# Will this change to a Trainium2 kernel pass its check?

The kernel runs 3 model parts in a row (gemma1b, dsv2, olmo1) on the 8 cores of one Trainium2 chip. It is written with Tile and Bass and kept as a source tree under src/, which a build step joins into one file. The check builds it, runs it in the instruction-level simulator with the race detector on, and compares the outputs with a reference. The source before the change passes.

## The change

~~~diff
--- a/src/dsv2/layer.py
+++ b/src/dsv2/layer.py
@@ -20,10 +20,14 @@
 def folding(env, m, w, tiles):
     freed = {}
     return (w, m.wtmp, env.c.gain), lambda s, i: [fold(env.nc, s, m, env.c, w, k, freed) for k in tiles(i)]
-def pack_q(env, m):
+def fold_q(env, m, tiles):
+    nc = env.nc
+    uses, work = folding(env, m, m.wq, lambda i: tiles)
+    with env.lanes.section("dsv2.fold_q", list(uses)) as s:
+        work(s, 0)
     with env.lanes.section("dsv2.pack", [m.wq, m.wqr]) as s:
         q = m.wq[:, :G, :].rearrange("p k (h e) -> p k h e", h=2)[:, :, :, 128:192]
-        s.pool.up(env.nc.gpsimd.tensor_copy(m.wqr[:].rearrange("p k (h e) -> p k h e", h=2), q))
+        s.pool.up(nc.gpsimd.tensor_copy(m.wqr[:].rearrange("p k (h e) -> p k h e", h=2), q))
 def pack_kv(env, m):
     with env.lanes.section("dsv2.pack", [m.wkv, m.wkr]) as s:
         kv = m.wkv[:, :G, 512:576].unsqueeze(2).to_broadcast([128, G, 2, 64])
--- a/src/schedule.py
+++ b/src/schedule.py
@@ -105,8 +105,7 @@
         more = d_layer.attention_loads(env, d)
         stream.batch(lifts[0])
         d_layer.pack_kv(env, d)
-        g_ffn.lift_piece(env, g, 0, 4, other=d_layer.folding(env, d, d.wq, lambda i: ((0, 1), (2, 3), (4, 5), (6, 7, 8))[i]))
-        d_layer.pack_q(env, d)
+        g_ffn.lift_piece(env, g, 0, 4, other=d_layer.folding(env, d, d.wq, lambda i: [i]))
         nc.scalar.preload_act_table_set(LOG_EXP)
         g_fold.run(env, g, False, d.y0a)
         r.gather(2, d.y0a[:, :FOLDED, :])
@@ -116,11 +115,12 @@
         stream.sent(env.lanes, [g.pause])
         stream.gate()
         stream.run((more["w_o"], *([load] for load in lifts[1:3])))
+        d_layer.fold_q(env, d, range(4, 9))
         nc.scalar.preload_act_table_set(GELU)
         g_ffn.lift_piece(env, g, 4, 7, banks=(3, 4, 0))
         d_ffn.prepare(env, d.up1)
         d_ffn.prepare_lower(env, d)
-        stream.run(([lifts[3]], d_layer.lower_loads(env, d)[0]))
+        stream.batch(lifts[3])
         nc.scalar.preload_act_table_set(LOG_EXP)
         d_queries.squares(env, d)
         d_queries.products(env, d, 0)
@@ -153,7 +153,7 @@
 def dsv2_ffn(env, d, g, o):
     stream = env.stream
     stream.gate()
-    stream.batch(*d_layer.lower_loads(env, d)[1])
+    stream.run(d_layer.lower_loads(env, d))
     more = o_layer.loads(env, o)
     stream.run((more["k"][:2], more["k"][2:]))
     env.nc.scalar.preload_act_table_set(LOG_EXP)
~~~

## Review

The diff moves part of the folding of m.wq out of lift_piece into a new section after stream.run, and shifts lower_loads to one later stream.run. This read opens src/schedule.py around the hunks: in which order do loads, sections, gates and other readers stand there?

~~~text
$ cat -n src/schedule.py | sed -n '85,164p'
85	        r.gather(5, g.h2c[:])
86	        stream.sent(env.lanes, [g.pause, g.pause, g.pause])
87	        setup.fill_rest(nc, env.lanes, env.arena, env.c, t)
88	def gemma_ffn(env, g, d):
89	    stream = env.stream
90	    stream.gate()
91	    down0, down1 = g_layer.lower_loads(env, g)
92	    more = d_layer.attention_loads(env, d)
93	    stream.run((down0, [more["w_kv"]], down1, [more["w_q"]], [more["w_lift"]]))
94	    d_ffn.prepare(env, d.gate0, d.gate1, d.up0)
95	    d_keys.prepare(env, d)
96	    g_ffn.first(env, g, d_layer.folding(env, d, d.wkv, lambda i: [i] if i < 5 else range(5, 9) if i == 8 else []))
97	def dsv2_attention(env, d, g, o):
98	    nc, tc, stream = env.nc, env.tc, env.stream
99	    lifts = d_layer.lift_loads(env, d)
100	    with Round(tc, [g.sumsa0[:], g.sumsa1[:], d.yall0[:], d.yall1[:], d.latall[:]]) as r:
101	        r.scatter(0, g.parta0[:])
102	        r.scatter(1, g.parta1[:])
103	        stream.sent(env.lanes)
104	        stream.gate()
105	        more = d_layer.attention_loads(env, d)
106	        stream.batch(lifts[0])
107	        d_layer.pack_kv(env, d)
108	        g_ffn.lift_piece(env, g, 0, 4, other=d_layer.folding(env, d, d.wq, lambda i: ((0, 1), (2, 3), (4, 5), (6, 7, 8))[i]))
109	        d_layer.pack_q(env, d)
110	        nc.scalar.preload_act_table_set(LOG_EXP)
111	        g_fold.run(env, g, False, d.y0a)
112	        r.gather(2, d.y0a[:, :FOLDED, :])
113	        r.gather(3, d.y0a[:, FOLDED:, :])
114	        d_latent.run(env, d)
115	        r.gather(4, d.lat[:])
116	        stream.sent(env.lanes, [g.pause])
117	        stream.gate()
118	        stream.run((more["w_o"], *([load] for load in lifts[1:3])))
119	        nc.scalar.preload_act_table_set(GELU)
120	        g_ffn.lift_piece(env, g, 4, 7, banks=(3, 4, 0))
121	        d_ffn.prepare(env, d.up1)
122	        d_ffn.prepare_lower(env, d)
123	        stream.run(([lifts[3]], d_layer.lower_loads(env, d)[0]))
124	        nc.scalar.preload_act_table_set(LOG_EXP)
125	        d_queries.squares(env, d)
126	        d_queries.products(env, d, 0)
127	        d_keys.rotary(env, d)
128	        d_queries.products(env, d, 1)
129	        d_queries.turn(env, d)
130	        d_keys.run(env, d)
131	    env.nc.gpsimd.tensor_copy(env.c.y0t[:, :, :OWN], d.y0a[:])
132	    d_scores.run(env, d)
133	def dsv2_out(env, d, g, o):
134	    stream = env.stream
135	    with Round(env.tc, [d.sumsx[:], d.sums0[:], d.sums1[:], d.hall2a[:], d.hall2b0[:], d.hall2b1[:], g.sumsb[:]]) as r:
136	        d_mix.start(env, d)
137	        r.scatter(0, d.partx[:])
138	        d_mix.products(env, d, 0)
139	        r.scatter(1, d.part0[:])
140	        d_mix.products(env, d, 1)
141	        r.scatter(2, d.part1[:])
142	        g_ffn.lower_piece(env, g, 0, 3)
143	        d_attn_out.run(env, d, False)
144	        r.gather(3, d.h2a[:])
145	        g_ffn.lower_piece(env, g, 3, 9)
146	        r.scatter(6, g.partb[:])
147	        d_attn_out.run(env, d, True)
148	        r.gather(4, d.h2b0[:])
149	        r.gather(5, d.h2b1[:])
150	        stream.sent(env.lanes, [g.pause, g.pause, g.pause])
151	        env.nc.scalar.preload_act_table_set(SILU)
152	        d_ffn.lift(env, d)
153	def dsv2_ffn(env, d, g, o):
154	    stream = env.stream
155	    stream.gate()
156	    stream.batch(*d_layer.lower_loads(env, d)[1])
157	    more = o_layer.loads(env, o)
158	    stream.run((more["k"][:2], more["k"][2:]))
159	    env.nc.scalar.preload_act_table_set(LOG_EXP)
160	    g_fold.start(env, g, True)
161	    d_ffn.pack_more(env, d)
162	    g_fold.finish(env, g, True, env.c.y0t)
163	    env.nc.scalar.preload_act_table_set(SILU)
164	    d_ffn.lift_piece(env, d, 0, 3, split=SPLIT)
~~~

schedule.py printed the old order: folding of d.wq in lift_piece at line 108, lower_loads(env, d)[0] at 123 and [1] at 156. This read opens src/dsv2/layer.py, which the diff edits: what do folding, lower_loads, lift_loads and attention_loads return, and which tiles and orders do they set?

~~~text
$ cat -n src/dsv2/layer.py | sed -n '1,80p'
1	from src.common.consts import ACT, ALU, gain
2	from src.common.stream import pieces
3	from src.dsv2.config import GEMMA_TILES as G, TILES
4	def rows(env, name):
5	    return env.ins["dsv2_" + name].rearrange("(k p) n -> p k n", p=128)
6	def attention_loads(env, m):
7	    loads = {name: (w, rows(env, name)) for w, name in ((m.wkv, "w_kv"), (m.wq, "w_q"), (m.lift, "w_lift"))}
8	    loads["w_o"] = pieces(m.wo, rows(env, "w_o"), (1,))
9	    return loads
10	def fold(nc, s, m, c, w, k, freed):
11	    g = lambda k: gain(c, "dsv2_g_a")[:, k : k + 1]
12	    if k + G < TILES:
13	        term = m.wtmp[:, k % 2, : w.shape[2]]
14	        if k - 2 in freed:
15	            nc.scalar.wait_ge(s.dve.sem, freed[k - 2])
16	        nc.vector.wait_ge(s.act.sem, s.act.up(nc.scalar.activation(term, w[:, k + G, :], ACT.Copy, scale=g(k + G))))
17	        freed[k] = s.dve.up(nc.vector.scalar_tensor_tensor(w[:, k, :], w[:, k, :], g(k), term, ALU.mult, ALU.add))
18	    else:
19	        freed[k] = s.dve.up(nc.vector.tensor_scalar(w[:, k, :], w[:, k, :], g(k), None, ALU.mult))
20	def folding(env, m, w, tiles):
21	    freed = {}
22	    return (w, m.wtmp, env.c.gain), lambda s, i: [fold(env.nc, s, m, env.c, w, k, freed) for k in tiles(i)]
23	def pack_q(env, m):
24	    with env.lanes.section("dsv2.pack", [m.wq, m.wqr]) as s:
25	        q = m.wq[:, :G, :].rearrange("p k (h e) -> p k h e", h=2)[:, :, :, 128:192]
26	        s.pool.up(env.nc.gpsimd.tensor_copy(m.wqr[:].rearrange("p k (h e) -> p k h e", h=2), q))
27	def pack_kv(env, m):
28	    with env.lanes.section("dsv2.pack", [m.wkv, m.wkr]) as s:
29	        kv = m.wkv[:, :G, 512:576].unsqueeze(2).to_broadcast([128, G, 2, 64])
30	        s.pool.up(env.nc.gpsimd.tensor_copy(m.wkr[:].rearrange("p k (r e) -> p k r e", r=2), kv))
31	def lift_loads(env, m):
32	    out = []
33	    for name, tensors in (("w_gate", (m.gate0, m.gate1)), ("w_up", (m.up0, m.up1))):
34	        for i, t in enumerate(tensors):
35	            out.append((t, rows(env, name)[:, 8 * i : 8 * i + 8, :], t[:, : 8 * 684].rearrange("p (k n) -> p k n", k=8)))
36	    return out
37	def lower_loads(env, m):
38	    out = []
39	    for i, t in enumerate((m.down0, m.down1)):
40	        down = env.ins["dsv2_w_down"][:, 1024 * i : 1024 * i + 1024]
41	        out.append([(t, down[:640, :].rearrange("(k p) n -> p k n", p=128), t[:, :5, :]), (t, down[640:, :], t[:44, 5, :])])
42	    return out
~~~

layer.py showed that folding uses w, m.wtmp and the gain with a fresh freed dictionary per call, and pack_q copies m.wq to m.wqr. Lifetimes of wq, wtmp and wqr come next, since the diff lengthens wtmp past gate1 and up0 loads. This read of src/dsv2/plan.py follows the file's name beside layer.py: where do these tiles lie?

~~~text
$ cat -n src/dsv2/plan.py | sed -n '1,70p'
1	from src.common.arena import BF16, CONST, F32, WEIGHT as W, WORK as A
2	TABLE = {
3	    "wkv": (W + 69312, [128, 16, 576], BF16),
4	    "wq": (W + 87744, [128, 16, 384], BF16),
5	    "wqr": (W + 100032, [128, 9, 128], BF16),
6	    "lift": (W + 104128, [128, 4, 512], BF16),
7	    "wo": (W + 108224, [128, 2, 2048], BF16),
8	    "gate0": (W + 116480, [128, 5568], BF16),
9	    "gate1": (W + 127616, [128, 5568], BF16),
10	    "up0": (W, [128, 5568], BF16),
11	    "up1": (W + 11136, [128, 5568], BF16),
12	    "down0": (W + 22272, [128, 6, 1024], BF16),
13	    "down1": (W + 34560, [128, 6, 1024], BF16),
14	    "wkr": (A + 25152, [128, 9, 128], BF16),
15	    "wtmp": (A + 39712, [128, 2, 576], F32),
16	    "y0a": (CONST + 5536, [128, 9, 32], BF16),
17	    "yall0": (W + 138752, [128, 8, 5, 32], BF16),
18	    "yall1": (W + 141312, [128, 8, 4, 32], BF16),
19	    "sqall": (W + 143360, [128, 9, 256], BF16),
20	    "rsq": (A + 53952, [128, 2], F32),
21	    "xga": (A + 13280, [128, 16, 6], F32),
22	    "xgb": (A + 13664, [128, 16, 26], F32),
23	    "sq": (A + 15328, [128, 9, 32], BF16),
24	    "sqa": (A + 15328, [128, 16, 6], BF16),
25	    "sqb": (A + 15520, [128, 16, 26], BF16),
26	    "lv": (A + 13280, [128, 4, 256], BF16),
27	    "rs": (A + 17376, [128, 32], F32),
28	    "lat": (A + 17504, [128, 5, 32], BF16),
29	    "latg": (A + 17824, [128, 4, 32], F32),
30	    "lsq": (A + 18336, [128, 4, 32], BF16),
31	    "lrs": (A + 18592, [128, 32], F32),
32	    "mixa": (A + 18720, [128, 2, 48], BF16),
33	    "mixb": (A + 18912, [128, 2, 208], BF16),
34	    "latall": (A + 29920, [128, 8, 5, 32], BF16),
35	    "q": (A + 32480, [128, 3, 256], BF16),
36	    "kn": (A + 34016, [128, 2, 256], BF16),
37	    "kr": (A + 16352, [128, 2, 256], BF16),
38	    "v": (A + 36064, [128, 2, 256], BF16),
39	    "t": (A + 47008, [128, 2, 256], F32),
40	    "kt": (A + 20736, [128, 2, 256], F32),
41	    "sm": (W + 146944, [128, 4, 256], F32),
42	    "st": (A + 53888, [128, 16], F32),
43	    "p": (W + 138752, [128, 4, 256], BF16),
44	    "inv": (W + 140800, [128, 2, 256], F32),
45	    "pt": (W + 144896, [128, 2, 2, 256], BF16),
46	    "partx": (A + 37088, [128, 8, 16, 6], BF16),
47	    "part0": (A + 38624, [128, 8, 8, 26], BF16),
48	    "part1": (A + 41952, [128, 8, 8, 26], BF16),
49	    "sumsx": (A + 22848, [128, 8, 16, 6], BF16),
50	    "sums0": (A + 24384, [128, 8, 8, 26], BF16),
51	    "sums1": (A + 27712, [128, 8, 8, 26], BF16),
52	    "x1": (A + 32480, [128, 16, 32], F32),
53	    "h2a": (A + 16352, [128, 16, 6], BF16),
54	    "h2b0": (A + 16544, [128, 8, 26], BF16),
55	    "h2b1": (A + 16960, [128, 8, 26], BF16),
56	    "hall2a": (A + 3328, [128, 8, 16, 6], BF16),
57	    "hall2b0": (A + 4864, [128, 8, 8, 26], BF16),
58	    "hall2b1": (A + 8192, [128, 8, 8, 26], BF16),
59	    "ha": (A + 17504, [128, 16, 48], BF16),
60	    "hb0": (A + 37088, [128, 8, 208], BF16),
61	    "hb1": (A + 40416, [128, 8, 208], BF16),
62	    "act": (A + 34560, [128, 3, 208], F32),
63	    "hida": (A + 19744, [128, 6, 48], BF16),
64	    "hidb": (A, [128, 6, 208], BF16),
65	    "parta": (A + 23232, [128, 8, 16, 6], BF16),
66	    "sumsa": (A + 24768, [128, 8, 16, 6], BF16),
67	    "partb0": (A + 37920, [128, 8, 8, 26], BF16),
68	    "partb1": (A + 41248, [128, 8, 8, 26], BF16),
69	    "sumsb0": (A + 44576, [128, 8, 8, 26], BF16),
70	    "sumsb1": (A + 47904, [128, 8, 8, 26], BF16),
~~~

The dsv2 table placed wtmp at A + 39712 with 128 by 2 by 576 F32, wq at W + 87744, down0 at W + 22272 and down1 at W + 34560. Gemma tiles live in parallel (g in the schedule's hunks), so this read of src/gemma1b/plan.py asks: which gemma tiles share the bytes of wtmp?

~~~text
$ cat -n src/gemma1b/plan.py | sed -n '1,70p'
1	from src.common.arena import BF16, CONST, F32, WEIGHT as W, WORK as A
2	TABLE = {
3	    "wk": (W, [128, 9, 256], BF16),
4	    "wv": (W + 4608, [128, 9, 256], BF16),
5	    "wq": (W + 9216, [128, 9, 256], BF16),
6	    "wo": (W + 13824, [128, 2, 1152], BF16),
7	    "gate": (W + 22080, [128, 9, 864], BF16),
8	    "up0": (W + 37632, [128, 7, 864], BF16),
9	    "up1": (W + 49728, [128, 2, 864], BF16),
10	    "down0": (W + 53184, [128, 7, 640], BF16),
11	    "down1": (W + 62144, [128, 7, 512], BF16),
12	    "xo": (A, [128, 1152], BF16),
13	    "xt": (A + 2304, [128, 9, 48], F32),
14	    "sq": (A + 4032, [128, 9, 48], BF16),
15	    "xg": (A + 4896, [128, 9, 48], F32),
16	    "rs": (A + 49600, [128, 48], F32),
17	    "kprod": (A + 6624, [128, 4, 48], F32),
18	    "ksq": (A + 7392, [128, 2, 48], BF16),
19	    "krs": (A + 7584, [128, 48], F32),
20	    "kvo": (A + 7776, [128, 4, 48], BF16),
21	    "kvall": (A + 8160, [128, 8, 4, 48], BF16),
22	    "xgo": (A + 11232, [128, 9, 48], BF16),
23	    "xq": (W + 69312, [128, 2, 1152], BF16),
24	    "sqq": (W + 73920, [128, 9, 192], BF16),
25	    "xgq": (A + 20544, [128, 9, 192], BF16),
26	    "vt": (A + 47008, [128, 2, 384], BF16),
27	    "v": (A + 43168, [128, 3, 256], BF16),
28	    "qprod": (A + 15168, [128, 4, 192], F32),
29	    "qsq": (A + 18240, [128, 2, 192], BF16),
30	    "rq": (A + 19008, [128, 2], F32),
31	    "rs2": (A + 19072, [128, 48], F32),
32	    "pause": (W + 79744, [128, 1024], BF16),
33	    "qt": (A + 19776, [128, 2, 192], BF16),
34	    "sm": (A + 20544, [128, 2, 384], F32),
35	    "p": (A + 23616, [128, 2, 384], BF16),
36	    "inv": (A + 25152, [128, 192], F32),
37	    "qraw": (A + 25920, [128, 2, 192], F32),
38	    "kraw": (A + 27456, [128, 2, 48], F32),
39	    "pt": (A + 28224, [128, 3, 192], BF16),
40	    "st": (A + 29376, [128, 16], F32),
41	    "mix": (A + 29440, [128, 2, 192], BF16),
42	    "yhead0": (A + 15168, [128, 8, 5, 24], BF16),
43	    "yhead1": (A + 17088, [128, 8, 4, 24], BF16),
44	    "ysums0": (A + 49792, [128, 8, 5, 24], BF16),
45	    "ysums1": (A + 51712, [128, 8, 4, 24], BF16),
46	    "t": (A + 30208, [128, 9, 48], F32),
47	    "h20": (A + 31936, [128, 5, 32], BF16),
48	    "h21": (A + 32256, [128, 4, 32], BF16),
49	    "h2c": (A + 32512, [128, 9, 16], BF16),
50	    "x1": (A + 45280, [128, 9, 32], F32),
51	    "x1b": (CONST + 1920, [128, 9, 16], F32),
52	    "hall0": (A + 32800, [128, 8, 5, 32], BF16),
53	    "hall1": (A + 35360, [128, 8, 4, 32], BF16),
54	    "hallc": (A + 37408, [128, 8, 9, 16], BF16),
55	    "act": (A, [128, 3, 256], F32),
56	    "hida": (A + 3072, [128, 7, 256], BF16),
57	    "hidb": (A + 52096, [128, 7, 128], BF16),
58	    "parta0": (A + 6912, [128, 8, 5, 32], BF16),
59	    "parta1": (A + 9472, [128, 8, 4, 32], BF16),
60	    "partb": (A, [128, 8, 9, 16], BF16),
61	    "sumsa0": (A + 20544, [128, 8, 5, 32], BF16),
62	    "sumsa1": (A + 23104, [128, 8, 4, 32], BF16),
63	    "sumsb": (A + 49792, [128, 8, 9, 16], BF16),
64	    "fold": (A + 11520, [128, 9, 32], F32),
65	    "fsq": (A + 12672, [128, 9, 32], BF16),
66	    "nat": (A + 20736, [128, 1152], BF16),
67	}
~~~

The gemma table showed hallc ending at A + 39712 and x1 starting at A + 45280; the gemma v entry at A + 43168 does fall in wtmp's range, and its lifetime remains to be read. The diff changes stream.run and stream.batch calls, so this grep asks: where are these methods, sections and lower-half readers?

~~~text
$ grep -rnE 'def (run|batch|gate|sent|pieces|section|prepare_lower|lift_piece)\b|stream\.(run|batch|gate|sent)|d\.wq|m\.wq|wqr|wtmp|[gm]\.v\b|m\.down[01]|class ' src
src/olmo1/mix.py:4:def run(env, m):
src/olmo1/mix.py:6:    with env.lanes.section("olmo.mix", [m.v, m.pt, m.vt, m.t, m.inv, m.mix, b[4], b[5]]) as s:
src/olmo1/mix.py:11:                last = nc.tensor.matmul(both(b[5][:, :PAIRS])[:, :, q], m.v[:, cached(q) + j, :], both(m.pt[:, j, :])[:, :, q], start=j == 0, stop=j == 1)
src/olmo1/layer.py:9:        "qkv": [(m.wq, rows("w_q")), (m.wk, rows("w_k")), (m.wv, rows("w_v"))],
src/olmo1/layer.py:10:        "v": [(m.v, cache("v_past"), wide(m.v))],
src/olmo1/cache.py:4:def run(env, m, chunk):
src/olmo1/token.py:3:def run(env, m):
src/olmo1/token.py:5:    uses = [m.hall, m.wq, m.wk, m.wv, m.qk, m.turned, m.qr, m.vt, m.prod, c.turn64, c.gain, *b[:3]]
src/olmo1/token.py:8:        for i, w in enumerate((m.wq, m.wk, m.wv)):
src/gemma1b/mix.py:4:def run(env, m):
src/gemma1b/mix.py:6:    with env.lanes.section("gemma.mix", [m.v, m.pt, m.inv, m.mix, m.wo, m.yhead0, m.yhead1, env.c.ones, *b]) as s:
src/gemma1b/mix.py:13:                last = nc.tensor.matmul(b[part][:, :Q], m.v[:, i, 128 * part : 128 * part + 128], m.pt[:, i, :], start=i == 0, stop=i == 2)
src/gemma1b/queries.py:4:def run(env, m):
src/gemma1b/queries.py:6:    uses = [m.xgq, m.sqq, m.wq, m.qprod, m.qraw, m.qsq, m.qt, m.rq, c.ones, c.gain, c.eps, c.csq, b[6], b[1], b[3]]
src/gemma1b/queries.py:12:                last = nc.tensor.matmul(bank[:, :Q], m.wq[:, k, 128 * part : 128 * part + 128], m.xgq[:, k, :], start=k == 0, stop=k == TILES - 1)
src/gemma1b/layer.py:6:    return (m.wk, runs("w_k")), (m.wq, runs("w_q")), (m.wv, runs("w_v")), (m.wo, rows(env, "w_o"))
src/gemma1b/layer.py:14:    for t, columns in ((m.down0, slice(0, 128 * SPLIT)), (m.down1, slice(128 * SPLIT, WIDTH))):
src/gemma1b/fold.py:4:def run(env, m, second, out):
src/gemma1b/ffn.py:16:    down = lambda n, k: m.down0[: ROWS[k], k, 128 * n : 128 * n + 128] if n < SPLIT else m.down1[: ROWS[k], k, 128 * (n - SPLIT) : 128 * (n - SPLIT) + 128]
src/gemma1b/ffn.py:24:    uses = [m.hall0, m.hall1, m.gate, m.up0, m.up1, m.down0, m.down1, m.act, m.hida, m.parta0, m.parta1, *b[:7], *other[0]]
src/gemma1b/ffn.py:32:def lift_piece(env, m, first, last, banks=(0, 1, 2), other=((), None)):
src/gemma1b/ffn.py:38:    with lanes.section("gemma.lower", [m.hidb, (m.down0, m.down1)[first // SPLIT], (m.down0, m.down1)[(last - 1) // SPLIT], m.partb, *b[3 : 3 + min(3, last - first)]]) as s:
src/gemma1b/scores.py:4:def run(env, m):
src/gemma1b/scores.py:6:    uses = [m.qt, m.rq, m.kvall, m.vt, m.v, m.sm, m.p, m.pt, m.st, c.mask1, c.ident, *b[:5]]
src/gemma1b/scores.py:30:        act.up(nc.scalar.copy(m.v[:].rearrange("p i e -> p (i e)"), half(b[4])[:, :768]))
src/gemma1b/attn_out.py:4:def run(env, m):
src/gemma1b/keys.py:5:def run(env, m, t):
src/schedule.py:36:def run(tc, ins, outs, stack):
src/schedule.py:56:        stream.batch(*loads, queue=nc.scalar)
src/schedule.py:58:    stream.run(([rows[0]], setup.own_angles(env.ins, t, pid), [rows[1]], [wv], [wq], setup.query_angles(env.ins, env.c, t, pid)))
src/schedule.py:66:        stream.sent(env.lanes)
src/schedule.py:67:        stream.gate()
src/schedule.py:69:        stream.run(([wo], [lifts[0]]))
src/schedule.py:79:        stream.sent(env.lanes)
src/schedule.py:80:        stream.gate()
src/schedule.py:81:        stream.run(([lifts[1]], [lifts[2]]))
src/schedule.py:86:        stream.sent(env.lanes, [g.pause, g.pause, g.pause])
src/schedule.py:90:    stream.gate()
src/schedule.py:93:    stream.run((down0, [more["w_kv"]], down1, [more["w_q"]], [more["w_lift"]]))
src/schedule.py:103:        stream.sent(env.lanes)
(97 lines in all)
~~~

The grep showed 40 of 97 lines, with no definitions in src/common. dsv2/layer.py line 2 imports pieces from src.common.stream, so this read opens src/common/stream.py: what do batch, run, gate and sent wait on, which semaphores do they count, and what argument shapes do run and batch take?

~~~text
$ cat -n src/common/stream.py | sed -n '1,70p'
1	class Stream:
2	    DEPTH = 8
3	    def __init__(self, tc):
4	        self.tc, self.turn = tc, 0
5	        self.sems = [tc.alloc_semaphore(f"stream{i}") for i in range(self.DEPTH)]
6	        self.left, self.ticks, self.need = tc.alloc_semaphore("left"), 0, 0
7	    def sent(self, lanes, pause=()):
8	        with lanes.section("sent", list(pause[:1])) as s:
9	            s.pool.up(self.tc.nc.gpsimd.nop())
10	            for t in pause:
11	                self.tc.nc.gpsimd.wait_ge(s.pool.sem, s.pool.n)
12	                s.pool.up(self.tc.nc.gpsimd.memset(t[:], 0.0))
13	            self.tc.nc.gpsimd.nop().then_inc(self.left, 1)
14	        self.ticks += 1
15	    def gate(self):
16	        self.need = self.ticks
17	    def batch(self, *loads, queue=None):
18	        queue = queue or self.tc.nc.sync
19	        sem = self.sems[self.turn % self.DEPTH]
20	        loads = list(loads)
21	        tensors = list({id(load[0]): load[0] for load in loads}.values())
22	        with self.tc.tile_critical(name=f"load{self.turn}", done={(sem, 16 * len(loads)): [t[:] for t in tensors]}):
23	            if self.need:
24	                queue.wait_ge(self.left, self.need)
25	                self.need = 0
26	            for tensor, source, *dst in loads:
27	                queue.dma_start(dst[0] if dst else tensor[:], source).then_inc(sem, 16)
28	        self.turn += 1
29	    def run(self, batches):
30	        for loads in batches:
31	            self.batch(*loads)
32	def pieces(tensor, source, cuts, dst=None):
33	    dst = tensor[:] if dst is None else dst
34	    edges = [0, *cuts, source.shape[1]]
35	    return [(tensor, source[:, a:z, :], dst[:, a:z, :]) for a, z in zip(edges, edges[1:])]
~~~

stream.py showed eight semaphores by turn, a wait on left set by gate before the first load, and done counts of 16 per load; batch order in the hunks stays up1, down0, down1. For wtmp's lost freed wait and down0's readers, this grep asks: where are lanes, sections, and other users of wq, wtmp, down0 and the arena defined?

~~~text
$ grep -rnE 'def section|class (Lanes|Lane|Section|Arena|Round)|wtmp|wqr|\bd\.wq\b|prepare_lower|pack_more|(A|WORK) \+ (39|40|41|42|43|44)[0-9]{3}|down0' src
src/gemma1b/layer.py:14:    for t, columns in ((m.down0, slice(0, 128 * SPLIT)), (m.down1, slice(128 * SPLIT, WIDTH))):
src/gemma1b/plan.py:10:    "down0": (W + 53184, [128, 7, 640], BF16),
src/gemma1b/plan.py:27:    "v": (A + 43168, [128, 3, 256], BF16),
src/gemma1b/ffn.py:16:    down = lambda n, k: m.down0[: ROWS[k], k, 128 * n : 128 * n + 128] if n < SPLIT else m.down1[: ROWS[k], k, 128 * (n - SPLIT) : 128 * (n - SPLIT) + 128]
src/gemma1b/ffn.py:24:    uses = [m.hall0, m.hall1, m.gate, m.up0, m.up1, m.down0, m.down1, m.act, m.hida, m.parta0, m.parta1, *b[:7], *other[0]]
src/gemma1b/ffn.py:38:    with lanes.section("gemma.lower", [m.hidb, (m.down0, m.down1)[first // SPLIT], (m.down0, m.down1)[(last - 1) // SPLIT], m.partb, *b[3 : 3 + min(3, last - first)]]) as s:
src/schedule.py:91:    down0, down1 = g_layer.lower_loads(env, g)
src/schedule.py:93:    stream.run((down0, [more["w_kv"]], down1, [more["w_q"]], [more["w_lift"]]))
src/schedule.py:108:        g_ffn.lift_piece(env, g, 0, 4, other=d_layer.folding(env, d, d.wq, lambda i: ((0, 1), (2, 3), (4, 5), (6, 7, 8))[i]))
src/schedule.py:122:        d_ffn.prepare_lower(env, d)
src/schedule.py:161:    d_ffn.pack_more(env, d)
src/common/arena.py:5:class Arena:
src/common/order.py:9:class Section:
src/common/order.py:35:class Lanes:
src/common/order.py:40:    def section(self, name, uses):
src/common/exchange.py:4:class Round:
src/dsv2/queries.py:8:    with env.lanes.section("dsv2.queries", [y, m.wq, m.wqr, *b[:3]]) as s:
src/dsv2/queries.py:12:                w = m.wqr[:, k, :] if n == 2 else m.wq[:, k, 192 * n : 192 * n + 128]
src/dsv2/layer.py:13:        term = m.wtmp[:, k % 2, : w.shape[2]]
src/dsv2/layer.py:22:    return (w, m.wtmp, env.c.gain), lambda s, i: [fold(env.nc, s, m, env.c, w, k, freed) for k in tiles(i)]
src/dsv2/layer.py:24:    with env.lanes.section("dsv2.pack", [m.wq, m.wqr]) as s:
src/dsv2/layer.py:26:        s.pool.up(env.nc.gpsimd.tensor_copy(m.wqr[:].rearrange("p k (h e) -> p k h e", h=2), q))
src/dsv2/layer.py:39:    for i, t in enumerate((m.down0, m.down1)):
src/dsv2/plan.py:5:    "wqr": (W + 100032, [128, 9, 128], BF16),
src/dsv2/plan.py:12:    "down0": (W + 22272, [128, 6, 1024], BF16),
src/dsv2/plan.py:15:    "wtmp": (A + 39712, [128, 2, 576], F32),
src/dsv2/plan.py:48:    "part1": (A + 41952, [128, 8, 8, 26], BF16),
src/dsv2/plan.py:61:    "hb1": (A + 40416, [128, 8, 208], BF16),
src/dsv2/plan.py:68:    "partb1": (A + 41248, [128, 8, 8, 26], BF16),
src/dsv2/plan.py:69:    "sumsb0": (A + 44576, [128, 8, 8, 26], BF16),
src/dsv2/ffn.py:8:def prepare_lower(env, m):
src/dsv2/ffn.py:9:    for t in (m.down0, m.down1):
src/dsv2/ffn.py:21:        lambda n, k: (m.down0, m.down1)[n // SPLIT][:, k, 128 * (n % SPLIT) : 128 * (n % SPLIT) + 128],
src/dsv2/ffn.py:55:    with env.lanes.section("dsv2.lower", [m.hida, m.down0, m.down1, m.parta, *b[:4]]) as s:
src/dsv2/ffn.py:59:def pack_more(env, m):
src/dsv2/ffn.py:61:        with env.lanes.section("dsv2.pack_more", [hall, out]) as s:
src/dsv2/ffn.py:71:    parts, downs = (m.partb0, m.partb1), (m.down0, m.down1)
~~~

The grep showed Section and Lanes in src/common/order.py, and wq, wqr readers in src/dsv2/queries.py after the diff's fold_q. It printed every line with wtmp in src: layer.py 13 and 22, plan.py 15. This read asks: what does section put before its first instructions, and does it order wtmp and wq across two sections?

~~~text
$ cat -n src/common/order.py | sed -n '1,80p'
1	ENGINES = ("pe", "act", "dve", "pool")
2	class Line:
3	    def __init__(self, sem):
4	        self.sem, self.n = sem, 0
5	    def up(self, ins):
6	        ins.then_inc(self.sem, 1)
7	        self.n += 1
8	        return self.n
9	class Section:
10	    def __init__(self, tc, name, sems, uses):
11	        self.tc, self.name, self.uses, self.done = tc, name, list(uses), {}
12	        self.lines = {e: Line(sems[e]) for e in ENGINES}
13	        self.early = set()
14	    def __enter__(self):
15	        self.pe, self.act, self.dve, self.pool = (self.lines[e] for e in ENGINES)
16	        self.ctx = self.tc.tile_critical(name=self.name, done=self.done)
17	        self.ctx.__enter__()
18	        return self
19	    def free(self, line, count, *tensors):
20	        self.done.setdefault((line.sem, count), []).extend(t[:] for t in tensors)
21	        self.early |= {id(t) for t in tensors}
22	    def release(self, *tensors):
23	        for line in self.lines.values():
24	            if line.n:
25	                self.free(line, line.n, *tensors)
26	    def warm(self):
27	        self.pool.up(self.tc.nc.gpsimd.nop())
28	    def __exit__(self, *exc):
29	        if exc[0] is None:
30	            last = [t[:] for t in self.uses if id(t) not in self.early]
31	            for line in self.lines.values():
32	                if line.n:
33	                    self.done.setdefault((line.sem, line.n), []).extend(last)
34	        return self.ctx.__exit__(*exc)
35	class Lanes:
36	    RING = 4
37	    def __init__(self, tc):
38	        self.tc, self.turn = tc, 0
39	        self.sets = [{e: tc.alloc_semaphore(f"lane_{e}{i}") for e in ENGINES} for i in range(self.RING)]
40	    def section(self, name, uses):
41	        sems = self.sets[self.turn % self.RING]
42	        self.turn += 1
43	        return Section(self.tc, name, sems, uses)
~~~

order.py showed sections drawing lane semaphores from a ring of four, with done counts given to tile_critical and waits left to it; nothing in it orders wtmp itself. The diff adds one section, shifting that ring. This grep in lib/concourse asks: how does tile_critical clear, reuse and wait on done semaphores?

~~~text
$ grep -rnE 'tile_critical|critical.*(done|sem)|done.*(sem_clear|clear|wait)|def .*critical|\bsem_clear' lib/concourse
(library or docs, not printed)
~~~

The grep pointed to lib/concourse/tile_rust.pyi: the signature of tile_critical begins at line 849, and comments on other functions mention it at lines 673, 823 and 829. This read of that file from line 845 asks: does entry order a section after earlier users of its tiles, and when are done semaphores cleared for the ring of four and the eight stream semaphores?

~~~text
$ cat -n lib/concourse/tile_rust.pyi | sed -n '845,915p'
(library or docs, not printed)
~~~

Of tile_critical, lines 845 to 915 of tile_rust.pyi showed the signature with its done map, not entry order or clearing. This grep in docs follows that argument name and asks: do the pages state what a later reader of a done tensor waits for, and how a semaphore used again by a later section is counted or cleared?

~~~text
$ grep -rnE 'done=|tile_critical.*(wait|sem|order|clear|again|count)|semaphore.*(again|reuse|two sections|later section|counts from|relative)' docs
(library or docs, not printed)
~~~

The grep pointed to docs/trainium-docs/programming-models/02-tile.md lines 118 to 160; line 147 says that the values in done are relative to each section's start, which lets several sections use one semaphore. This read asks: at entry with done, which engines wait for earlier users of wtmp, and what orders reuse of a semaphore?

~~~text
$ cat -n docs/trainium-docs/programming-models/02-tile.md | sed -n '116,172p'
(library or docs, not printed)
~~~

The page at lines 147 to 157 answered for a section with done=: its values count from entry, Tile holds a body instruction behind prior work on whatever tensors that instruction uses, and an increment of a listed semaphore waits for the previous section's count. The instructions in fold_q that access wtmp and wq therefore wait for earlier work on them. Left open: d_latent's reads, src/gemma1b/ffn.py lift_piece's loop, and src/dsv2/ffn.py bodies. Does the changed kernel pass?

## Verdict

1. The change folds wq tiles 0 to 3 in lift_piece, tiles 4 to 8 in fold_q, packs wqr there, and loads down0 with down1 after the later gate.
2. wtmp slots: before, one freed dictionary ordered slot reuse. fold_q starts an empty one, so tiles 4 and 5 carry no scalar wait on freed in the body (the vector wait for the activation, layer.py 16, stays). wq, wtmp and gain are listed uses (layer.py 22, order.py 28 to 33), and Tile adds the wait on the earlier section's values (02-tile.md 153). Tile 6 waits for freed[4]; tiles 7 and 8 use no term if TILES is 16, as wq's shape says. Closed.
3. wtmp bytes run from A + 39712 to A + 44320 (2 x 576 x 4 = 4608). hallc ends at 37408 + 2304 = 39712. Dsv2 part0 and part1 belong likely to d_mix, later. Gemma v is likely dead. No live overlap was found.
4. wq and wqr: the printed reader, queries.py 8 to 12, likely runs from schedule.py 126. d_latent was not read; open, small.
5. down0: batch order and stream turns stay; the gate's wait moves to down0 on the same queue. Readers likely come after schedule.py 156, since down1 was loaded there before; open, small.
6. Lane ring: one more section shifts it; for semaphores listed in done, values start at the section's entry and an increment first waits for the previous section's count (02-tile.md 147, 157). Closed.
7. The weightiest risk, wtmp reuse, comes out ordered.

Forecast: passes.

## The check

~~~text
tile_stack_gemma1b_dsv2_olmo1.py: 48 modules, 1896 lines
Relative error of output 0 in the simulator: 4.982e-03
Relative error of output 1 in the simulator: 6.575e-03
Relative error of output 2 in the simulator: 7.438e-03
1 passed
~~~

## What the pass rests on

The check answered that the changed kernel passes, but not which guard mattered or the points left open. From points 4 and 5 of the verdict, this grep over src/dsv2 asks: which lines there access wq, wqr, down0 or down1, and is any reader of wq other than queries.py placed in d_latent?

~~~text
$ grep -rnE 'm\.wqr?\b|m\.down[01]|def |fold_q' src/dsv2
src/dsv2/latent.py:5:def run(env, m):
src/dsv2/mix.py:4:def start(env, m):
src/dsv2/mix.py:42:def products(env, m, half):
src/dsv2/queries.py:5:def products(env, m, half):
src/dsv2/queries.py:8:    with env.lanes.section("dsv2.queries", [y, m.wq, m.wqr, *b[:3]]) as s:
src/dsv2/queries.py:12:                w = m.wqr[:, k, :] if n == 2 else m.wq[:, k, 192 * n : 192 * n + 128]
src/dsv2/queries.py:15:def squares(env, m):
src/dsv2/queries.py:19:def _roots(env, s, m, bank):
src/dsv2/queries.py:26:def turn(env, m):
src/dsv2/output.py:5:def rows(env, m, half, every, place):
src/dsv2/output.py:10:def buffers(env):
src/dsv2/output.py:12:def store(env, every, half, out):
src/dsv2/layer.py:4:def rows(env, name):
src/dsv2/layer.py:6:def attention_loads(env, m):
src/dsv2/layer.py:7:    loads = {name: (w, rows(env, name)) for w, name in ((m.wkv, "w_kv"), (m.wq, "w_q"), (m.lift, "w_lift"))}
src/dsv2/layer.py:10:def fold(nc, s, m, c, w, k, freed):
src/dsv2/layer.py:20:def folding(env, m, w, tiles):
src/dsv2/layer.py:23:def fold_q(env, m, tiles):
src/dsv2/layer.py:25:    uses, work = folding(env, m, m.wq, lambda i: tiles)
src/dsv2/layer.py:26:    with env.lanes.section("dsv2.fold_q", list(uses)) as s:
src/dsv2/layer.py:28:    with env.lanes.section("dsv2.pack", [m.wq, m.wqr]) as s:
src/dsv2/layer.py:29:        q = m.wq[:, :G, :].rearrange("p k (h e) -> p k h e", h=2)[:, :, :, 128:192]
src/dsv2/layer.py:30:        s.pool.up(nc.gpsimd.tensor_copy(m.wqr[:].rearrange("p k (h e) -> p k h e", h=2), q))
src/dsv2/layer.py:31:def pack_kv(env, m):
src/dsv2/layer.py:35:def lift_loads(env, m):
src/dsv2/layer.py:41:def lower_loads(env, m):
src/dsv2/layer.py:43:    for i, t in enumerate((m.down0, m.down1)):
src/dsv2/fold.py:4:def _run(env, m, name, sums, tiles, a, z, bank):
src/dsv2/fold.py:12:def first(env, m):
src/dsv2/fold.py:14:def second(env, m, half):
src/dsv2/ffn.py:5:def prepare(env, *tensors):
src/dsv2/ffn.py:8:def prepare_lower(env, m):
src/dsv2/ffn.py:9:    for t in (m.down0, m.down1):
src/dsv2/ffn.py:11:def _lift(nc, s, m, banks, tiles, hid, moving, columns, split):
src/dsv2/ffn.py:18:def _lower(nc, s, m, banks, outs, hid, out, ready, columns, beside=None, halves=None):
src/dsv2/ffn.py:21:        lambda n, k: (m.down0, m.down1)[n // SPLIT][:, k, 128 * (n % SPLIT) : 128 * (n % SPLIT) + 128],
src/dsv2/ffn.py:25:def lift(env, m):
src/dsv2/ffn.py:32:        def products(into, i, halves, w):
src/dsv2/ffn.py:53:def lower(env, m):
src/dsv2/ffn.py:55:    with env.lanes.section("dsv2.lower", [m.hida, m.down0, m.down1, m.parta, *b[:4]]) as s:
(50 lines in all)
~~~

The check passed; its lines did not show the loop that calls the folding work. From schedule.py's lift_piece call, this read of src/gemma1b/ffn.py asks: with which indices does lift_piece call other?

~~~text
$ cat -n src/gemma1b/ffn.py | sed -n '1,50p'
1	from src.common import ffn
2	from src.common.consts import ACT
3	from src.gemma1b.config import FIRST, HIDDEN_TILES, LATE, OWN, SPLIT, TILES
4	TILES_ROWS = [(i, rows) for i, (_, rows) in enumerate(HIDDEN_TILES)]
5	AT = [at for at, _ in HIDDEN_TILES]
6	ROWS = [rows for _, rows in HIDDEN_TILES]
7	def _lift(nc, s, m, banks, tiles, hid, moving, columns, split=0, between=None):
8	    return ffn.lift(
9	        nc, s, banks, tiles, TILES,
10	        lambda i, k: m.gate[:, k, AT[i] : AT[i] + ROWS[i]],
11	        lambda i, k: m.up0[:, k, AT[i] : AT[i] + ROWS[i]] if k < LATE else m.up1[:, k - LATE, AT[i] : AT[i] + ROWS[i]],
12	        moving,
13	        ACT.Gelu_apprx_tanh, lambda i: m.act[:, i, :], lambda i: hid[: ROWS[i], i, :], columns, split, between=between,
14	    )
15	def _lower(nc, s, m, banks, outs, hid, out, ready, columns, halves=None, between=None):
16	    down = lambda n, k: m.down0[: ROWS[k], k, 128 * n : 128 * n + 128] if n < SPLIT else m.down1[: ROWS[k], k, 128 * (n - SPLIT) : 128 * (n - SPLIT) + 128]
17	    ffn.lower(
18	        nc, s, banks, outs, len(ROWS), down,
19	        lambda k: hid[: ROWS[k], k, :], ready,
20	        out, columns, lambda bank: bank.rearrange("p (c t) -> p c t", c=8), halves, between,
21	    )
22	def first(env, m, other):
23	    nc, b = env.nc, env.banks
24	    uses = [m.hall0, m.hall1, m.gate, m.up0, m.up1, m.down0, m.down1, m.act, m.hida, m.parta0, m.parta1, *b[:7], *other[0]]
25	    with env.lanes.section("gemma.ffn", uses) as s:
26	        s.warm()
27	        moving = lambda k: m.hall0[:, :, k, :] if k < SPLIT else m.hall1[:, :, k - SPLIT, :]
28	        ready = _lift(nc, s, m, b[0:6], TILES_ROWS, m.hida, moving, 8 * FIRST, SPLIT)
29	        s.release(m.hall0, m.hall1, m.gate, m.up0, m.up1, m.act, *b[:3])
30	        out = ffn.in_halves(SPLIT, m.parta0, m.parta1)
31	        _lower(nc, s, m, b[3:7], range(TILES), m.hida, out, ready, 8 * FIRST, (SPLIT, m.parta0, m.parta1), lambda i: other[1](s, i))
32	def lift_piece(env, m, first, last, banks=(0, 1, 2), other=((), None)):
33	    nc, lanes, b = env.nc, env.lanes, [env.banks[i] for i in banks]
34	    with lanes.section("gemma.lift", [m.hallc, m.gate, m.up0, m.up1, m.act, m.hidb, *b[: min(3, last - first)], *other[0]]) as s:
35	        _lift(nc, s, m, b[0:3], TILES_ROWS[first:last], m.hidb, lambda k: m.hallc[:, :, k, :], 8 * (OWN - FIRST), between=other[1] and (lambda i: other[1](s, i)))
36	def lower_piece(env, m, first, last):
37	    nc, lanes, b = env.nc, env.lanes, env.banks
38	    with lanes.section("gemma.lower", [m.hidb, (m.down0, m.down1)[first // SPLIT], (m.down0, m.down1)[(last - 1) // SPLIT], m.partb, *b[3 : 3 + min(3, last - first)]]) as s:
39	        _lower(nc, s, m, b[3:6], range(first, last), m.hidb, lambda n: m.partb[:, :, n, :], (), 8 * (OWN - FIRST))
~~~

The grep answered that queries.py alone in its printed lines reads wq and wqr outside layer.py; ten of 50 lines were not printed. The read showed lift_piece passing i to other, but not the range of i. This trial asks: what does the check say if fold_q's folding and packing share one section?

The section edge between the folding and the packing in fold_q guards tiles 4 to 8 of wq. DVE writes them there, and the Pool copy to wqr reads columns of tiles 0 to 8. At the edge Tile makes Pool wait for the folding section's act and dve counts. With one section for both, Tile adds no wait between instructions of the body, and no wait_ge on Pool stands before the copy. Pool can then read wq while DVE is still folding it, so the race detector should report a RaceCondition between the DVE write and the Pool read of wq.

~~~diff
--- a/src/dsv2/layer.py
+++ b/src/dsv2/layer.py
@@ -23,9 +23,8 @@
 def fold_q(env, m, tiles):
     nc = env.nc
     uses, work = folding(env, m, m.wq, lambda i: tiles)
-    with env.lanes.section("dsv2.fold_q", list(uses)) as s:
+    with env.lanes.section("dsv2.fold_q", [*uses, m.wqr]) as s:
         work(s, 0)
-    with env.lanes.section("dsv2.pack", [m.wq, m.wqr]) as s:
         q = m.wq[:, :G, :].rearrange("p k (h e) -> p k h e", h=2)[:, :, :, 128:192]
         s.pool.up(nc.gpsimd.tensor_copy(m.wqr[:].rearrange("p k (h e) -> p k h e", h=2), q))
 def pack_kv(env, m):
~~~

Data race: the race detector should stop the run with a RaceCondition on wq, between a DVE fold of one of tiles 4 to 8 and the Pool copy to wqr in src/dsv2/layer.py.

~~~text
tile_stack_gemma1b_dsv2_olmo1.py: 48 modules, 1895 lines
E   concourse.bass_interp.WorkerRaceCondition: Worker process crashed during simulation: 1 (exit code 1), 2 (exit code 1), 3 (exit code 1), 4 (exit code 1), 5 (exit code 1), 6 (exit code 1), 7 (exit code 1), 8 (exit code 1)
E   Worker 1 raised bass_rust.RaceCondition: Single-core race (core 0)
E   READ(timed_kernel/dsv2_wq_176) without proper synchronization with prior op WRITE(timed_kernel/dsv2_wq_176) which is DVE instruction #118, but this READ is only synchronized with DVE instructions through #117.
E   Prior Instruction I-1559 : DVE TensorScalarPtr wait:S[DMAHOSTGEN2_88]>=32 out=[dt.bfloat16@timed_kernel/dsv2_wq_176_set+1536:[[6144, 128], [1, 384]]] in=[dt.bfloat16@timed_kernel/dsv2_wq_176_set+1536:[[6144, 128], [1, 384]], dt.float32@timed_kernel/const_gain_99_set+44:[[94, 128], [1, 1]], dt.float32@timed_kernel/dsv2_wtmp_187_set:[[1152, 128], [1, 384]]] op0=AluOpType.mult reverse0=False op1=AluOpType.add reverse1=False apply_transpose=False is_tensor_scalar_addr=False is_scalar_tensor_tensor=True is_tensor_tensor_scan=False negate_second_output=False  update:S[lane_dve0]++1 layer=timed_kernel
E   Current Instruction I-1569 :  PL TensorCopy wait:S[lane_pe3]>=19 out=[dt.bfloat16@timed_kernel/dsv2_wqr_177_set:[[1152, 128], [1, 1152]]] in=[dt.bfloat16@timed_kernel/dsv2_wq_176_set+128:[[6144, 128], [192, 18], [1, 64]]]  update:S[lane_pool0]++1 layer=timed_kernel
E   Prior WRITE AP: PhysicalAccessPattern(ap=[[6144, 128], [1, 384]], offset=1536, dtype=dt.bfloat16, dynamic_ap_info=None, memref='timed_kernel/dsv2_wq_176', memsetref='timed_kernel/dsv2_wq_176_set', shape_register=None, bass_ap=None)
E   Current READ AP: PhysicalAccessPattern(ap=[[6144, 128], [192, 18], [1, 64]], offset=128, dtype=dt.bfloat16, dynamic_ap_info=None, memref='timed_kernel/dsv2_wq_176', memsetref='timed_kernel/dsv2_wq_176_set', shape_register=None, bass_ap=None)
E   Shadow view of prior WRITE:1034
E   Shadow view of current READ:1038
E   Prior Instruction Traceback:
E     File "test_sim_stack_gemma1b_dsv2_olmo1.py", line 1161, in test_tile_stack_gemma1b_dsv2_olmo1
E       _rtest()
E     File "test_sim_stack_gemma1b_dsv2_olmo1.py", line 867, in test_tile_stack_gemma1b_dsv2_olmo1
E       _ret = tile_stack_gemma1b_dsv2_olmo1_kernel(tc, ins, outs)
E     File "src/main.py:17, in tile_stack_gemma1b_dsv2_olmo1_kernel
E       schedule__run(tc, {name: ap for name, ap in ins.items()}, outs, stack)
E     File "src/schedule.py:46, in schedule__run
E       schedule__dsv2_attention(env, d, g, o)
E     File "src/schedule.py:118, in schedule__dsv2_attention
E       dsv2_layer__fold_q(env, d, range(4, 9))
E     File "src/dsv2/layer.py:27, in dsv2_layer__fold_q
E       work(s, 0)
E     File "src/dsv2/layer.py:22, in <lambda>
E       return (w, m.wtmp, env.c.gain), lambda s, i: [dsv2_layer__fold(env.nc, s, m, env.c, w, k, freed) for k in tiles(i)]
E     File "src/dsv2/layer.py:17, in dsv2_layer__fold
E       freed[k] = s.dve.up(nc.vector.scalar_tensor_tensor(w[:, k, :], w[:, k, :], g(k), term, common_consts__ALU.mult, common_consts__ALU.add))
E   Current Instruction Traceback:
E     File "test_sim_stack_gemma1b_dsv2_olmo1.py", line 1161, in test_tile_stack_gemma1b_dsv2_olmo1
E       _rtest()
E     File "test_sim_stack_gemma1b_dsv2_olmo1.py", line 867, in test_tile_stack_gemma1b_dsv2_olmo1
E       _ret = tile_stack_gemma1b_dsv2_olmo1_kernel(tc, ins, outs)
E     File "src/main.py:17, in tile_stack_gemma1b_dsv2_olmo1_kernel
E       schedule__run(tc, {name: ap for name, ap in ins.items()}, outs, stack)
E     File "src/schedule.py:46, in schedule__run
E       schedule__dsv2_attention(env, d, g, o)
E     File "src/schedule.py:118, in schedule__dsv2_attention
E       dsv2_layer__fold_q(env, d, range(4, 9))
E     File "src/dsv2/layer.py:29, in dsv2_layer__fold_q
E       s.pool.up(nc.gpsimd.tensor_copy(m.wqr[:].rearrange("p k (h e) -> p k h e", h=2), q))
E   caused by RuntimeError: in instruction I-1569: OpDebugInfo(OpDebugInfoData { op_name: None, tensorizer_id: None, filename: Some("tile_stack_gemma1b_dsv2_olmo1.py"), lineno: Some(545), bass_funcname: Some("dsv2_layer__fold_q"), kernel_name: Some("test_tile_stack_gemma1b_dsv2_olmo1:timed_kernel"), 
E   (The other workers' errors are in this exception's `raised`, and on stderr.)
1 failed
~~~

## Why

In src/dsv2/layer.py, fold_q folds tiles 4 to 8 of wq in one section and copies to wqr on Pool in a second. The first lists wq among its uses, so order.py's exit puts wq in done under its final act and dve counts. With both in one section and no Pool wait_ge before the copy, the run failed with a RaceCondition: the Pool read of wq was synchronized with DVE only through #117, while the fold of tile 4 (offset 1536) was #118. That run bears out the boundary before the copy; the runs do not isolate the reuse of wtmp with a fresh freed dictionary or the later load of down0.

In these runs, the wqr copy held in a section after wq's folding and raced when it shared the section of the last folds without a Pool wait for them.

Read before the verdict: src/schedule.py:85-164, src/dsv2/layer.py:1-80, src/dsv2/plan.py:1-70, src/gemma1b/plan.py:1-70, src/common/stream.py:1-70, src/common/order.py:1-80, lib/concourse/tile_rust.pyi:845-915, docs/trainium-docs/programming-models/02-tile.md:116-172.
